# Will this change to a Trainium2 kernel pass its check?

The kernel runs 3 model parts in a row (llama1b, internvit, internlm) on the 8 cores of one Trainium2 chip. It is written with Tile and Bass and kept as a source tree under src/, which a build step joins into one file. The check builds it, runs it in the instruction-level simulator with the race detector on, and compares the outputs with a reference. The source before the change passes.

## The change

~~~diff
--- /dev/null
+++ b/src/common/ping.py
@@ -0,0 +1,20 @@
+from concourse.replica_groups import get_cc_xor_peer_info
+from src.common.lanes import Gate
+def ping(e, order):
+    e.ping_n = getattr(e, "ping_n", 0) + 1
+    e.pings = {r: Gate(e.tc, f"ping{e.ping_n}_{r}", []) for r in range(1, 8)}
+    if not hasattr(e, "ping_said"):
+        e.ping_said = Gate(e.tc, "pingsaid", [])
+    for r in e.pings:
+        e.pings[r].raise_by(1)
+    g = e.nc.gpsimd
+    for arm in g.switch_core_id(n=512):
+        rank = arm.logical % 8
+        to = get_cc_xor_peer_info(arm.logical, rank, node_id_4=arm.node_id_4)
+        if rank:
+            g.remote_sem_update(e.pings[rank].sem, e.ping_said.sem, pid=to.peer_pid, routing_id=to.peer_routing_id, dma_engine_mask=to.peer_dma_mask & -to.peer_dma_mask)
+    for arm in e.nc.sync.switch_core_id(n=512):
+        if arm.logical % 8 == 0:
+            for r in order:
+                e.nc.sync.wait_ge(e.pings[r].sem, e.pings[r].count)
+
--- a/src/steps.py
+++ b/src/steps.py
@@ -1,4 +1,5 @@
 from src.common import consts, rank0, vectors, warm
+from src.common.ping import ping
 from src.internlm import down as lm_down
 from src.internlm import fold as lm_fold
 from src.internlm import front as lm_front
@@ -35,6 +36,8 @@
     e.stream.want(*held[:n])
     del held[:n]
 def after_early(e, step, pid, held):
+    if step in ():
+        ping(e, {"R0": [1, 2, 3, 4, 5, 6, 7], "R5": [7, 6, 5, 4, 3, 2, 1], "B0": [4, 5, 6, 7, 1, 2, 3], "B1": [3, 2, 1, 7, 6, 5, 4]}[step])
     if step == "k0":
         consts.picker(e)
     elif step == "F2":
@@ -88,6 +91,8 @@
     halves = {"R": f"r{2 * int(step[1:]) + 1}"}.get(step[0], step)
     if halves in SENDS:
         SENDS[halves](e)
+    if step in ("L2",):
+        ping(e, {"L2": [1, 2, 3, 4, 5, 6, 7], "L5": [7, 6, 5, 4, 3, 2, 1], "W4": [4, 5, 6, 7, 1, 2, 3], "P0": [3, 2, 1, 7, 6, 5, 4]}[step])
     if step in TABLES:
         e.nc.scalar.preload_act_table_set(TABLES[step])
     if step == "s3":
~~~

## Review

The change adds src/common/ping.py and calls ping at step L2 from src/steps.py. The first question is what the Gate class in src/common/lanes.py does, where its semaphores come from and who else uses it.

~~~text
$ grep -rnE 'Gate\b|remote_sem_update|switch_core_id' src
src/llama/early.py:10:    for arm in g.switch_core_id(n=512):
src/common/rank0.py:36:    for arm in g.switch_core_id(n=512):
src/common/sections.py:2:from src.common.lanes import Gate
src/common/sections.py:5:    end, done = Gate(e.tc, f"{name}_end", []), {}
src/common/lanes.py:25:class Gate:
src/common/env.py:4:from src.common.lanes import Gate, Lane
src/common/env.py:20:        g = Gate(self.tc, name, tensors)
src/common/exchange.py:20:        word = e.nc.gpsimd.remote_sem_update_broadcast(gate.sem, said.sem, replica_group_size=8, release=buffers, **how)
~~~

The grep placed Gate at src/common/lanes.py line 25, with users in sections.py and env.py, and showed a broadcast form in exchange.py line 20. How does Gate allocate its semaphore, and what do raise_by and count do?

~~~text
$ cat -n src/common/lanes.py | sed -n '1,80p'
1	from src.common.names import AF, OP
2	class Lane:
3	    def __init__(self, tc, eng, name):
4	        self.eng, self.name, self.sem, self.count, self.seen = eng, name, tc.alloc_semaphore(name), 0, {}
5	    def mark(self, ins):
6	        ins.then_inc(self.sem, 1)
7	        self.count += 1
8	        return self.sem, self.count
9	    def last(self):
10	        return self.sem, self.count
11	    def settle(self):
12	        self.wait(self.last())
13	    def wait(self, *marks):
14	        for m in marks:
15	            if m is not None and self.seen.get(m[0].num, 0) < m[1]:
16	                self.eng.wait_ge(*m)
17	                self.seen[m[0].num] = m[1]
18	    def copy(self, out, in_, scale=None):
19	        act = self.name == "act"
20	        if scale is None:
21	            return (self.eng.copy if act else self.eng.tensor_copy)(out=out, in_=in_)
22	        if act:
23	            return self.eng.activation(out=out, in_=in_, func=AF.Copy, scale=scale)
24	        return self.eng.tensor_scalar(out=out, in0=in_, scalar1=scale, scalar2=None, op0=OP.mult)
25	class Gate:
26	    def __init__(self, tc, name, tensors):
27	        self.name, self.sem, self.count, self.tensors = name, tc.alloc_semaphore(name), 0, tensors
28	    def raise_by(self, n):
29	        self.count += n
30	        return self.sem, self.count
~~~

Gate takes its own semaphore through alloc_semaphore and raise_by adds to a Python count and returns it with the semaphore. Where do remote_sem_update and its increments stand in the library?

~~~text
$ grep -rnE 'remote_sem_update|remote_sem_inc|RemoteSemUpdate|local_sem_inc' lib/concourse
(library or docs, not printed)
~~~

The grep pointed to lib/concourse/bass.py lines 788 to 790 as wrappers over Rust methods and to race_detector.pyi line 210, without a signature. The ping hunk in after_early is gated on an empty tuple. What do SENDS and the late steps of src/steps.py do around step L2, before and after the place the ping enters?

~~~text
$ cat -n src/steps.py | sed -n '80,150p'
80	SENDS = {
81	    "L2": lambda e: tail.send_left(e, 0), "L4": lambda e: tail.send_left(e, 1), "L5": lambda e: tail.send_left(e, 2),
82	    "b0": lambda e: tail.send_right(e, 0, 2), "r7": lambda e: tail.send_right(e, 2, 4), "r9": lambda e: tail.send_right(e, 4, 5),
83	    **{f"W{u}": lambda e, u=u: iv_attention.send(e, u, u + 1) for u in range(5)},
84	    "G0": lambda e: (iv_down.send(e, 0, 1), tail.send_right(e, 5, 7)), "G2": lambda e: iv_down.send(e, 1, 3), "G4": lambda e: iv_down.send(e, 3, 5),
85	}
86	TABLES = {"N0": GELU}
87	def after_late(e, step):
88	    halves = {"R": f"r{2 * int(step[1:]) + 1}"}.get(step[0], step)
89	    if halves in SENDS:
90	        SENDS[halves](e)
91	    if step in TABLES:
92	        e.nc.scalar.preload_act_table_set(TABLES[step])
93	    if step == "s3":
94	        lm_fold.release(e, 0, 1)
95	    elif step == "N0":
96	        e.exchange.credit("part2 free", [e.arena.h3Tb[:]], [e.at[o, "sent"] for o in ("o20", "o21", "o22", "o23", "o24")])
97	    elif step == "L2":
98	        iv_front.ones(e)
99	        iv_fold.biases(e)
100	    elif step == "p1":
101	        for q in range(2):
102	            e.stream.release(("w_down", q), e.at["down"], e.at["h21", "got"])
103	    elif step == "Q1":
104	        e.stream.release("w2_qkv", e.at["qkv2", 1])
105	    elif step == "c55":
106	        e.exchange.credit("hid free", [t[:] for t in (e.arena.h4T, e.arena.recv4a, e.arena.recv4b, e.arena.y4)], [e.at["down"]])
107	    elif step == "b2":
108	        lm_down.residual(e)
109	def run_early(e, order, pid, held):
110	    for step in order.split():
111	        EARLY[step[0]](e, int(step[1]))
112	        after_early(e, step, pid, held)
113	def run_late(e, order):
114	    for step in order.split():
115	        if step in "[]":
116	            e.kept = e.banks.keep(1 if step == "[" else 0)
117	            continue
118	        LATE[step[0]](e, int(step[1:]))
119	        after_late(e, step)
~~~

After its LATE call, step L2 runs tail.send_left(e, 0), then ping, then iv_front.ones and iv_fold.biases. Hazards to settle are the ping amount against the wait for 1, ping_said never waited, queue order on gpsimd and sync. How does sections.py wrap these steps for Tile, and how do its gates end?

~~~text
$ cat -n src/common/sections.py | sed -n '1,60p'
1	from contextlib import contextmanager
2	from src.common.lanes import Gate
3	@contextmanager
4	def section(e, name, stored):
5	    end, done = Gate(e.tc, f"{name}_end", []), {}
6	    with e.tc.tile_critical(name=name, done=done):
7	        yield
8	        for g in e.gates:
9	            if g.name in stored:
10	                done[g.sem, g.count] = [t[:] for t in g.tensors]
11	            elif all(lane.seen.get(g.sem.num, 0) < g.count for lane in e.lanes):
12	                e.pool.wait((g.sem, g.count))
13	        for lane in e.lanes[:4]:
14	            lane.settle()
15	        for lane in e.lanes[:3]:
16	            lane.eng.sem_inc(end.sem, 1)
17	        done[end.raise_by(3)] = [*(t[:] for t in e.arena.touched.values()), e.banks.tensor[:], *(e.stream.tensors[s][:] for s in sorted(e.stream.touched))]
~~~

sections.py lines 8 to 12 list the gates of e.gates in done or make gpsimd wait unless a lane has already seen the count. Does env.py record every gate made through e.gate, so that a direct Gate in ping escapes some list?

~~~text
$ cat -n src/common/env.py | sed -n '1,60p'
1	from src.common.arena import Arena
2	from src.common.banks import Banks
3	from src.common.exchange import Exchange
4	from src.common.lanes import Gate, Lane
5	from src.common.places import NOW
6	from src.common.stream import Stream
7	class Env:
8	    def __init__(self, tc, ins, outs):
9	        nc = tc.nc
10	        self.tc, self.nc, self.ins, self.outs = tc, nc, ins, outs
11	        self.pe, self.act, self.dve = Lane(tc, nc.tensor, "pe"), Lane(tc, nc.scalar, "act"), Lane(tc, nc.vector, "dve")
12	        self.pool, self.sp = Lane(tc, nc.gpsimd, "pool"), Lane(tc, nc.sync, "sp")
13	        self.lanes = [self.pe, self.act, self.dve, self.pool, self.sp]
14	        self.gates, self.at = [], {}
15	        self.arena = Arena(nc)
16	        self.banks = Banks(nc)
17	        self.stream = Stream(self, self.arena.slots, NOW)
18	        self.exchange = Exchange(self)
19	    def gate(self, name, tensors):
20	        g = Gate(self.tc, name, tensors)
21	        self.gates.append(g)
22	        return g
~~~

env.py lines 19 to 22 are what appends to e.gates, so the eight Gates built in ping get no closing wait. The exact amount of a word to one peer is still open. Which increments does a library user of the word with a mask wait for?

~~~text
$ cat -n lib/concourse/kernels/custom_comms/ring_alltoall.py | sed -n '590,640p'
(library or docs, not printed)
~~~

Whether the word with a one-bit mask counts 1 on its receiver is still open. Which lines of ring_alltoall.py or its neighbours take the mask of the word and the count of the matching wait?

~~~text
$ grep -rnE '& -|lowest|one engine|single engine|popcount|bit_count|per engine|single_dma|one_engine' lib/concourse/kernels/custom_comms
(library or docs, not printed)
~~~

ring_alltoall.py lines 604 to 614 wait for 1 on both the remote and the local semaphore of a one-bit mask, so ping's count of 1 matches; that example does wait for the local side. The remote amount is closed by the library example, while the fate of ping_said at the end is not. Where does the library clear semaphores at a kernel's or context's end?

~~~text
$ grep -rnE 'sem_clear|clear_semaphores|reset_sems|semaphore.*(cleared|clears|zeroed)|clears? .*semaphore' lib/concourse
(library or docs, not printed)
~~~

The grep pointed to lib/concourse/tile_rust.pyi line 735, which says the semaphore of tc.alloc_semaphore comes cleared, or is cleared at some point. When does it state that the clear happens?

~~~text
$ cat -n lib/concourse/tile_rust.pyi | sed -n '722,760p'
(library or docs, not printed)
~~~

tile_rust.pyi lines 735 to 737 say such semaphores are cleared and freed at the close of the context, or before that by free_semaphores in a critical section, so ping_said is cleared without any wait for its increments. What does the race detector's stub name on clears, increments and descriptor rings?

~~~text
$ grep -rnE '[Cc]lear|unordered|fifo|FIFO|ring|[Ss]em.*(race|inc)|[Rr]ace.*[Ss]em' lib/concourse/race_detector.pyi
(library or docs, not printed)
~~~

The grep pointed to race_detector.pyi lines 125 to 142 and 195 to 206 for descriptor rings; it did not name a report for clears. What do lines 20 to 99 say is reported for semaphores?

~~~text
$ cat -n lib/concourse/race_detector.pyi | sed -n '20,99p'
(library or docs, not printed)
~~~

Lines 20 to 99 of race_detector.pyi name a SemaphoreRace class but do not show whether an unwaited increment before a clear is reported. That hazard stays open and weighs most, because nothing awaits ping_said. Does the check of the changed kernel report the clear of ping_said?

## Verdict

1. The diff adds eight Gates at step L2: seven ping semaphores and ping_said. Ranks 1 to 7 send one word each from gpsimd to rank 0, where sync waits for each ping.
2. Amount: a library example, ring_alltoall.py lines 604 to 614, uses the same one-bit mask and waits for 1 on both sides. Each ping semaphore has one sender, so its wait for 1 is met by one increment.
3. Deadlock: steps.py after_late places the send and the wait in one traced step behind tail.send_left. The words do not wait for rank 0's sync, so a cycle is unlikely, although not every wait ahead on gpsimd was opened.
4. Closing waits: e.gate (env.py lines 19 to 22) puts its gates into e.gates, and sections.py lines 8 to 12 list those in done or make gpsimd wait unless a lane has already seen the count. ping builds Gate directly, so ping_said is outside e.gates; its local increment has no wait.
5. tile_rust.pyi lines 735 to 737 say that semaphores of alloc_semaphore are cleared at the close of the context, or before that by free_semaphores in a critical section. The clear of ping_said on ranks 1 to 7 therefore has no wait behind that increment.
6. Open: how the detector treats that clear, whether a later ring completion proves the increment, and whether eight more semaphores fit. The unordered clear weighs most and likely fires as a semaphore race.

Forecast: semaphore race.

## The check

~~~text
tile_stack_llama1b_internvit_internlm.py: 53 modules, 1650 lines
E   concourse.bass_interp.WorkerRaceCondition: Worker process crashed during simulation: 2 (exit code 1), 3 (exit code 1), 4 (exit code 1), 5 (exit code 1), 6 (exit code 1), 7 (exit code 1), 8 (exit code 1)
E   Worker 2 raised bass_rust.SemaphoreRace: Pool (I-22673) clears semaphore 174:pingsaid from 1 to 0 but is not ordered after these increments of it, which may then land after it:
E     Pool (I-3276) (incremented it to 1)
E   (The other workers' errors are in this exception's `raised`, and on stderr.)
1 failed
~~~

## Finding the cause

The run reported SemaphoreRace on Pool's clear of semaphore 174:pingsaid, with Pool (I-3276) as the unordered increment on Worker 2, and workers 2 to 8 crashed. Does check.log name any other semaphore or a report from worker 1?

~~~text
$ grep -rnE 'SemaphoreRace|clears semaphore|Worker 1 |DataRace|ping[0-9]' check.log
30:bass_rust.SemaphoreRace: Pool (I-22673) clears semaphore 174:pingsaid from 1 to 0 but is not ordered after these increments of it, which may then land after it:
45:bass_rust.SemaphoreRace: Pool (I-22673) clears semaphore 174:pingsaid from 1 to 0 but is not ordered after these increments of it, which may then land after it:
60:bass_rust.SemaphoreRace: Pool (I-22673) clears semaphore 174:pingsaid from 1 to 0 but is not ordered after these increments of it, which may then land after it:
75:bass_rust.SemaphoreRace: Pool (I-22673) clears semaphore 174:pingsaid from 1 to 0 but is not ordered after these increments of it, which may then land after it:
90:bass_rust.SemaphoreRace: Pool (I-22673) clears semaphore 174:pingsaid from 1 to 0 but is not ordered after these increments of it, which may then land after it:
105:bass_rust.SemaphoreRace: Pool (I-22673) clears semaphore 174:pingsaid from 1 to 0 but is not ordered after these increments of it, which may then land after it:
120:bass_rust.SemaphoreRace: Pool (I-22673) clears semaphore 174:pingsaid from 1 to 0 but is not ordered after these increments of it, which may then land after it:
136:E   Worker 2 raised bass_rust.SemaphoreRace: Pool (I-22673) clears semaphore 174:pingsaid from 1 to 0 but is not ordered after these increments of it, which may then land after it:
~~~

check.log prints the report on pingsaid on eight lines (seven reports and the summary's repeat for Worker 2), and this grep finds none of the seven ping semaphores and no report of Worker 1. Does a closing wait on ping_said, with one increment on the core that sends no word as well, clear that report?

The message names semaphore 174:pingsaid, cleared by Pool (I-22673) from 1 to 0 without an order after its increment by Pool (I-3276), on Worker 2. ping.py passes ping_said.sem as the local semaphore of remote_sem_update, which ranks 1 to 7 send, and no line waits for it. ping builds it with Gate directly, so it is not in e.gates (env.py lines 19 to 22) and misses the closing wait of sections.py lines 8 to 12. Its count is also never raised. The context then clears it. The patch makes it a gate of e.gates with one count per ping. Rank 0 sends no word, so its arm adds that count itself.

~~~diff
--- a/src/common/ping.py
+++ b/src/common/ping.py
@@ -4,7 +4,8 @@
     e.ping_n = getattr(e, "ping_n", 0) + 1
     e.pings = {r: Gate(e.tc, f"ping{e.ping_n}_{r}", []) for r in range(1, 8)}
     if not hasattr(e, "ping_said"):
-        e.ping_said = Gate(e.tc, "pingsaid", [])
+        e.ping_said = e.gate("pingsaid", [])
+    e.ping_said.raise_by(1)
     for r in e.pings:
         e.pings[r].raise_by(1)
     g = e.nc.gpsimd
@@ -13,6 +14,8 @@
         to = get_cc_xor_peer_info(arm.logical, rank, node_id_4=arm.node_id_4)
         if rank:
             g.remote_sem_update(e.pings[rank].sem, e.ping_said.sem, pid=to.peer_pid, routing_id=to.peer_routing_id, dma_engine_mask=to.peer_dma_mask & -to.peer_dma_mask)
+        else:
+            g.sem_inc(e.ping_said.sem, 1)
     for arm in e.nc.sync.switch_core_id(n=512):
         if arm.logical % 8 == 0:
             for r in order:
~~~

The check likely passes: gpsimd waits for pingsaid to reach 1 at the end of the section on each core, so the clear comes after the increment. The likeliest remaining trouble is a second report on rank 0 that the first run ended too early to show.

~~~text
tile_stack_llama1b_internvit_internlm.py: 53 modules, 1653 lines
Relative error of output 0 in the simulator: 4.124e-03
Relative error of output 1 in the simulator: 5.475e-03
Relative error of output 2 in the simulator: 6.655e-03
1 passed
~~~

The fix was run again with one part left out at a time (lines of the changed kernel):
- src/common/ping.py:7: needed; without it: E   concourse.bass_interp.WorkerRaceCondition: Worker process crashed during simulation: 2 (exit code 1), 3 (exit code 1), 4 (exit code 1), 5 (exit code 1), 6 (exit code 1), 7 (exit code 1), 8 (exit c
- src/common/ping.py:16: needed; without it: E   concourse.bass_interp.DeadlockException: Deadlock detected!

## Why

In src/common/ping.py, ranks 1 to 7 send a word whose local semaphore is ping_said. The change built ping_said with Gate directly, outside e.gates, so the closing loop of src/common/sections.py (lines 8 to 12) skipped it, and ping.py waits for the ping semaphores alone. The run reported SemaphoreRace: Pool clears pingsaid without being ordered after its increment. With ping_said from e.gate, its count raised, and rank 0 adding the increment that no word brings it, the check passed. Without the part at line 7 a WorkerRaceCondition returned; without the part at line 16 the run deadlocked. The listed parts do not separate e.gate from the raised count.

To carry away: here a word's local semaphore outside e.gates and unawaited failed at the clear; from e.gate, with its raised count reached on every core, it held.

Read before the verdict: src/common/lanes.py:1-80, src/steps.py:80-150, src/common/sections.py:1-60, src/common/env.py:1-60, lib/concourse/kernels/custom_comms/ring_alltoall.py:590-640, lib/concourse/tile_rust.pyi:722-760, lib/concourse/race_detector.pyi:20-99.
